# Will this change to a Trainium2 kernel pass its check?

The kernel runs 3 model parts in a row (aimv2, helium, llama1b) on the 8 cores of one Trainium2 chip. It is written with Tile and Bass and kept as a source tree under src/, which a build step joins into one file. The check builds it, runs it in the instruction-level simulator with the race detector on, and compares the outputs with a reference. The source before the change passes.

## The change

~~~diff
--- a/src/outputs.py
+++ b/src/outputs.py
@@ -4,7 +4,8 @@
 def store_middle(k, a, b, after):
     sp = k.nc.sync
     sp.keepalive_nop([sp.lower_ap(t[:]) for t in after])
-    k.exchange.store([(rows(k.outs[1], 0), b.yN[0][:]), (rows(k.outs[0], 3).rearrange("p (r c) -> p r c", c=P), a.yN[3][:])])
+    y0 = [(rows(k.outs[0], t).rearrange("p (r c) -> p r c", c=P), a.yN[t][:]) for t in (2, 3)]
+    k.exchange.store([(rows(k.outs[1], 0), b.yN[0][:]), *y0])
 def rows(out, t):
     return out[t * P : (t + 1) * P, :]
 def send_y2(k, c):
--- a/src/schedule.py
+++ b/src/schedule.py
@@ -96,25 +96,26 @@
         (products, a, b, 0, 0), (rounded, b, 0, 0), (sums, b, 0), (roots, b, 0), (products, a, b, 0, 1), (swap, b, 0, 0),
         (products, a, b, 0, 2), (rounded, b, 0, 1), (rotate, b, 0, 0), (swap, b, 0, 1), (values, b, 0), (spread, b, 0), (table, b, 0), (rotate, b, 0, 1), (own, a, b, 0),
         (warm, 4, 3),
-        (scores, b, 0, 0), (scores, b, 0, 1), (exponents, b, 0, 0), (exponents, b, 0, 1), (fold, a, 2), (send_z, a, 2), (warm, 4, 3), (divide, b, 0, 0), (weights, b, 0, 0, dve), (divide, b, 0, 1), (warm, 4, 1),
-        *mix(0, 0), (weights, b, 0, 1, dve), (warm, 4, 1), *mix(0, 1),
-        (turn, a, 3), (down, a, 3, dve, act), (a_up.squares, a, 0, act), (up, a, 0, 0), keys[0], (a_up.sums, a, 0), (a_up.roots, a, 0),
-        (a_up.activate, a, 0), (up, a, 0, 1), (send_down, a, 3), (a_up.multiply, a, 0), keys[1], (a_fold.all_rows, a, 1, act, 3), (turn, a, 0),
+        (scores, b, 0, 0), (scores, b, 0, 1), (exponents, b, 0, 0), (exponents, b, 0, 1), (fold, a, 2), (send_z, a, 2),
+        (a_up.squares, a, 0, act), (up, a, 0, 0), (divide, b, 0, 0), (weights, b, 0, 0, dve), (divide, b, 0, 1), (warm, 2, 1),
+        *mix(0, 0), (weights, b, 0, 1, dve), (warm, 2, 1), *mix(0, 1),
+        (turn, a, 3), (down, a, 3, dve, act), keys[0], (a_up.sums, a, 0), (a_up.roots, a, 0), (a_up.activate, a, 0), (up, a, 0, 1), (send_down, a, 3),
+        (a_up.multiply, a, 0),
         (h_project.run, b, 0), (l_loads.load_front, c, [b.mixb[0]]), (l_loads.load_cache, c, "k", [1], [b.mixb[0]]),
-        (sq, a, b, 1, dve), (l_enter.pick, b, c), (l_enter.send, c), (products, a, b, 1, 0), (rounded, b, 1, 0), (sums, b, 1), (roots, b, 1),
+        (sq, a, b, 1, dve), (l_enter.pick, b, c), (l_enter.send, c), (turn, a, 0), (products, a, b, 1, 0), (rounded, b, 1, 0), (sums, b, 1), (roots, b, 1),
         (products, a, b, 1, 1), (swap, b, 1, 0), (products, a, b, 1, 2), (rounded, b, 1, 1), (rotate, b, 1, 0), (swap, b, 1, 1), (values, b, 1),
-        (spread, b, 1), (table, b, 1), (rotate, b, 1, 1), (own, a, b, 1), (fold, a, 3), (send_z, a, 3), keys[2], (a_fold.all_rows, a, 2, act, 3), (outputs.store_y0, a, 1, 2),
+        (spread, b, 1), (table, b, 1), (rotate, b, 1, 1), (own, a, b, 1), (fold, a, 3), (send_z, a, 3), keys[1],
         (scores, b, 1, 0), (scores, b, 1, 1), (l_qkv.tables, c),
         (l_enter.gain, c), (l_loads.load_cache, c, "v", [0, 1], [c.xR]), (l_loads.load_back, c, [c.xR]), (exponents, b, 1, 0), (exponents, b, 1, 1),
         (l_qkv.products, c, 0), (l_enter.sums, c), (l_enter.roots, c), (l_qkv.scale_tables, c), (divide, b, 1, 0), (divide, b, 1, 1),
-        (l_qkv.products, c, 1), (l_qkv.rotate, c), (weights, b, 1, 0, act), (weights, b, 1, 1, act), keys[3],
-        (l_scores.spread, c), *mix(1, 0), *mix(1, 1), (h_project.send, b, 0), (warm, 2, 1), (l_scores.scores, c),
+        (l_qkv.products, c, 1), (l_qkv.rotate, c), (weights, b, 1, 0, act), (weights, b, 1, 1, act), keys[2], keys[3],
+        (l_scores.spread, c), *mix(1, 0), *mix(1, 1), (h_project.send, b, 0), (a_fold.all_rows, a, 1, act, 0), (outputs.store_y0, a, 1), (l_scores.scores, c),
         (l_scores.exponents, c), (sq, a, b, 2, dve), (products, a, b, 2, 0), (sums, b, 2), (roots, b, 2), (products, a, b, 2, 1), (rounded, b, 2, 0),
         (l_scores.divide, c), (products, a, b, 2, 2), (rounded, b, 2, 1), (swap, b, 2, 0), (l_mix.turn, c), (values, b, 2),
         (l_mix.values, c), (rotate, b, 2, 0), (swap, b, 2, 1), (spread, b, 2), (table, b, 2), (rotate, b, 2, 1), (own, a, b, 2), (warm, 6, 2),
         (l_mix.lift, c), (l_mix.send, c),
         (scores, b, 2, 0), (scores, b, 2, 1), (exponents, b, 2, 0), (exponents, b, 2, 1), (down, a, 0, dve, act), (send_down, a, 0),
-        (a_fold.all_rows, a, 3, act, 2), (warm, 3, 3), (divide, b, 2, 0), (weights, b, 2, 0, dve), (divide, b, 2, 1), (warm, 3, 1), *mix(2, 0),
+        (a_fold.all_rows, a, 3, act, 2), (a_fold.all_rows, a, 2, dve, 3), (warm, 1, 2), (divide, b, 2, 0), (weights, b, 2, 0, dve), (divide, b, 2, 1), (warm, 3, 1), *mix(2, 0),
         (weights, b, 2, 1, act), (warm, 3, 2), *mix(2, 1), (l_project.run, b, c), (outputs.send_y2, c), (outputs.store_middle, a, b, [c.ys]),
         (h_project.run, b, 1), (h_project.send, b, 1), (fold, a, 0), (a_fold.rows, a, 0), (a_fold.send_rows, a, 0),
         (h_project.run_first, b, 2), (h_project.run_half, b, 2, 0), (h_project.send_half, b, 0), (h_project.run_half, b, 2, 1), (h_project.send_half, b, 1),
~~~

## Review

The diff moves a_fold.all_rows calls, swaps engine and buffer arguments, drops an argument from outputs.store_y0 and alters store_middle. Starting from the hunk in src/schedule.py: what order do the surrounding calls hold before the change?

~~~text
$ cat -n src/schedule.py | sed -n '60,139p'
60	    gain = lambda lane, w, tiles: (a_up.gains, a, lane, w, tiles)
61	    scale = lambda lane, half, tiles: (h_weights.scale, b, lane, half, tiles)
62	    sq, up, sums, roots = a_up.squares, a_up.products, a_up.sums, a_up.roots
63	    activate, multiply, turn, down, send_down = a_up.activate, a_up.multiply, a_up.turn, a_down.run, a_down.send
64	    queries, keys, values = a_qkv.copy_queries, a_qkv.copy_keys, a_qkv.copy_values
65	    return [
66	        (a_qkv.gains_qk, a), (a_qkv.gains_v, a), (a_norm.diagonals, a), (a_qkv.products_qk, a),
67	        (a_qkv.products_v, a, range(6)), (queries, a, 1, 1), (keys, a), (queries, a, 2, 2),
68	        (scores, a, 1), (a_qkv.products_v, a, (6, 7)), (scores, a, 2), (scores, a, 3), (exponents, a, 1), (values, a),
69	        (queries, a, 0, 1), (scores, a, 0), (exponents, a, 2),
70	        (warm, 4, 2), (weights, a, 1), (exponents, a, 3), (warm, 5, 2), (copy, a, 1, dve), (mix, a, 1), (send_mix, a, 1),
71	        (weights, a, 2), (warm, 6, 1), (copy, a, 2, act), (exponents, a, 0), (mix, a, 2), (send_mix, a, 2),
72	        (weights, a, 3), (warm, 5, 2), (copy, a, 3, dve), (mix, a, 3), (send_mix, a, 3),
73	        (gains.turn, 4, 2), (weights, a, 0), (warm, 6, 1), (copy, a, 0, act), (warm, 4, 3),
74	        (project, a, 1), (send_x1, a, 1), gain(dve, a.wg, range(3)), (mix, a, 0),
75	        (project, a, 2), (send_x1, a, 2), gain(dve, a.wg, range(3, 8)), gain(act, a.wu, range(2)),
76	        (project, a, 3), (send_x1, a, 3), (send_mix, a, 0), (h_loads.load_front, b, [a.x1s[3]]), (l_loads.load_cache, c, "k", [0], [a.x1s[3]]), gain(dve, a.wu, range(4, 8)), gain(act, a.wu, range(2, 4)), (warm, 4, 6),
77	        (sq, a, 1, dve),
78	        (up, a, 1, 0), (sums, a, 1), (roots, a, 1), (activate, a, 1), (up, a, 1, 1), (multiply, a, 1),
79	        (turn, a, 1), (down, a, 1, dve, act), (send_down, a, 1),
80	        (sq, a, 2, dve), (up, a, 2, 0), (h_weights.twice, b), (sums, a, 2), (roots, a, 2), scale(dve, 0, range(3)), (activate, a, 2),
81	        (up, a, 2, 1), (sq, a, 3, act), scale(dve, 0, (3, 4)), (multiply, a, 2), (h_weights.angles, b, (4, 5)), (turn, a, 2),
82	        (project, a, 0), scale(dve, 0, (5, 6, 7)), scale(act, 1, (0,)), scale(dve, 1, (5, 6, 7)), (warm, 2, 1),
83	        (a_fold.run, a, 1), (a_fold.send, a, 1), scale(act, 1, (1, 2, 3)), (down, a, 2, act, act), (send_down, a, 2), scale(act, 1, (4,)),
84	        (h_weights.add_up, b, (0, 1, 2, 3, 5, 6, 7, 4)), (up, a, 3, 0), (sums, a, 3), (roots, a, 3), (activate, a, 3), (up, a, 3, 1), (send_x1, a, 0),
85	        (multiply, a, 3), (warm, 7, 1),
86	    ]
87	def helium(k, a, b, c):
88	    act, dve = k.act, k.dve
89	    scores, exponents, divide, weights, keys = h_att.scores, h_att.exponents, h_att.divide, h_att.weights, l_cache.steps(k, c)
90	    up, turn, down, send_down, fold, send_z = a_up.products, a_up.turn, a_down.run, a_down.send, a_fold.run, a_fold.send
91	    sq, products, sums, roots, rounded, spread = h_norm.squares, h_qkv.products, h_norm.sums, h_norm.roots, h_qkv.rounded, h_norm.spread
92	    swap, values, table, rotate, own = h_qkv.swap, h_qkv.values, h_norm.table, h_qkv.rotate, h_project.own_columns
93	    mix = lambda t, h: [(h_att.mix, b, t, h), (h_att.send, b, t, h)]
94	    return [
95	        (sq, a, b, 0, act), (h_loads.load_back, b, [a.zR[0]]), (l_loads.load_queries, c, [a.zR[0]]),
96	        (products, a, b, 0, 0), (rounded, b, 0, 0), (sums, b, 0), (roots, b, 0), (products, a, b, 0, 1), (swap, b, 0, 0),
97	        (products, a, b, 0, 2), (rounded, b, 0, 1), (rotate, b, 0, 0), (swap, b, 0, 1), (values, b, 0), (spread, b, 0), (table, b, 0), (rotate, b, 0, 1), (own, a, b, 0),
98	        (warm, 4, 3),
99	        (scores, b, 0, 0), (scores, b, 0, 1), (exponents, b, 0, 0), (exponents, b, 0, 1), (fold, a, 2), (send_z, a, 2), (warm, 4, 3), (divide, b, 0, 0), (weights, b, 0, 0, dve), (divide, b, 0, 1), (warm, 4, 1),
100	        *mix(0, 0), (weights, b, 0, 1, dve), (warm, 4, 1), *mix(0, 1),
101	        (turn, a, 3), (down, a, 3, dve, act), (a_up.squares, a, 0, act), (up, a, 0, 0), keys[0], (a_up.sums, a, 0), (a_up.roots, a, 0),
102	        (a_up.activate, a, 0), (up, a, 0, 1), (send_down, a, 3), (a_up.multiply, a, 0), keys[1], (a_fold.all_rows, a, 1, act, 3), (turn, a, 0),
103	        (h_project.run, b, 0), (l_loads.load_front, c, [b.mixb[0]]), (l_loads.load_cache, c, "k", [1], [b.mixb[0]]),
104	        (sq, a, b, 1, dve), (l_enter.pick, b, c), (l_enter.send, c), (products, a, b, 1, 0), (rounded, b, 1, 0), (sums, b, 1), (roots, b, 1),
105	        (products, a, b, 1, 1), (swap, b, 1, 0), (products, a, b, 1, 2), (rounded, b, 1, 1), (rotate, b, 1, 0), (swap, b, 1, 1), (values, b, 1),
106	        (spread, b, 1), (table, b, 1), (rotate, b, 1, 1), (own, a, b, 1), (fold, a, 3), (send_z, a, 3), keys[2], (a_fold.all_rows, a, 2, act, 3), (outputs.store_y0, a, 1, 2),
107	        (scores, b, 1, 0), (scores, b, 1, 1), (l_qkv.tables, c),
108	        (l_enter.gain, c), (l_loads.load_cache, c, "v", [0, 1], [c.xR]), (l_loads.load_back, c, [c.xR]), (exponents, b, 1, 0), (exponents, b, 1, 1),
109	        (l_qkv.products, c, 0), (l_enter.sums, c), (l_enter.roots, c), (l_qkv.scale_tables, c), (divide, b, 1, 0), (divide, b, 1, 1),
110	        (l_qkv.products, c, 1), (l_qkv.rotate, c), (weights, b, 1, 0, act), (weights, b, 1, 1, act), keys[3],
111	        (l_scores.spread, c), *mix(1, 0), *mix(1, 1), (h_project.send, b, 0), (warm, 2, 1), (l_scores.scores, c),
112	        (l_scores.exponents, c), (sq, a, b, 2, dve), (products, a, b, 2, 0), (sums, b, 2), (roots, b, 2), (products, a, b, 2, 1), (rounded, b, 2, 0),
113	        (l_scores.divide, c), (products, a, b, 2, 2), (rounded, b, 2, 1), (swap, b, 2, 0), (l_mix.turn, c), (values, b, 2),
114	        (l_mix.values, c), (rotate, b, 2, 0), (swap, b, 2, 1), (spread, b, 2), (table, b, 2), (rotate, b, 2, 1), (own, a, b, 2), (warm, 6, 2),
115	        (l_mix.lift, c), (l_mix.send, c),
116	        (scores, b, 2, 0), (scores, b, 2, 1), (exponents, b, 2, 0), (exponents, b, 2, 1), (down, a, 0, dve, act), (send_down, a, 0),
117	        (a_fold.all_rows, a, 3, act, 2), (warm, 3, 3), (divide, b, 2, 0), (weights, b, 2, 0, dve), (divide, b, 2, 1), (warm, 3, 1), *mix(2, 0),
118	        (weights, b, 2, 1, act), (warm, 3, 2), *mix(2, 1), (l_project.run, b, c), (outputs.send_y2, c), (outputs.store_middle, a, b, [c.ys]),
119	        (h_project.run, b, 1), (h_project.send, b, 1), (fold, a, 0), (a_fold.rows, a, 0), (a_fold.send_rows, a, 0),
120	        (h_project.run_first, b, 2), (h_project.run_half, b, 2, 0), (h_project.send_half, b, 0), (h_project.run_half, b, 2, 1), (h_project.send_half, b, 1),
121	        (outputs.close,), (outputs.store_last, a, b, c),
122	    ]
~~~

The schedule showed all_rows for tile 1 after keys[1] and tile 2 before store_y0; the change delays both and gives tile 1 a last argument of 0, and moves squares/up of tile 0 before (down, a, 3). It left open what a_fold is; what do all_rows' arguments mean in the aimv2 fold source?

~~~text
$ cat -n src/aimv2/fold.py | sed -n '1,70p'
1	from src.common import matmul
2	from src.common.arena import AIMV2, wide
3	from src.common.types import ALU, CORES, P
4	def run(k, p, t):
5	    nc, number, bank = k.nc, AIMV2.fold[t], k.bank[AIMV2.fold[t]]
6	    out = bank[:, 0:P]
7	    k.take(k.pe, number)
8	    n = k.pe.add(matmul.accumulate(nc, out, [(k.consts.ident[:], p.dnR[t][:, r, :]) for r in range(CORES)]))
9	    k.pe.over(p.dnR[t])
10	    k.dve.wait(n)
11	    p.at["folded", t] = n = k.dve.add(nc.vector.tensor_tensor(p.ys[t][:], out, p.x1f[t][:], ALU.add))
12	    k.give(n, number)
13	    k.dve.over(bank, p.x1f[t], p.ys[t])
14	def send(k, p, t):
15	    k.exchange.gather(p.zR[t - 1][:], p.ys[t][:], "R p c -> S p R c")
16	def all_rows(k, p, t, lane, number):
17	    nc, bank = k.nc, k.bank[number]
18	    out = wide(bank)[:].rearrange("p (r c) -> p r c", r=CORES)
19	    k.take(k.pe, number)
20	    for r in range(CORES):
21	        inst = nc.tensor.transpose(out[:, r, :], p.zR[t - 1][:, r, :], k.consts.ident[:])
22	    n = k.pe.add(inst)
23	    k.pe.over(p.zR[t - 1])
24	    lane.wait(n)
25	    inst = nc.scalar.copy(p.yN[t][:], out) if lane is k.act else nc.vector.tensor_copy(p.yN[t][:], out)
26	    k.give(lane.add(inst), number)
27	    lane.over(bank, p.yN[t])
28	def rows(k, p, t):
29	    nc, number, bank = k.nc, AIMV2.out[t], k.bank[AIMV2.out[t]]
30	    out = wide(bank)[:, 0:P]
31	    k.take(k.pe, number)
32	    k.pe.wait(p.at["folded", t])
33	    n = k.pe.add(nc.tensor.transpose(out, p.ys[t][:], k.consts.ident[:]))
34	    k.pe.over(p.ys[t])
35	    k.act.wait(n)
36	    k.give(k.act.add(nc.scalar.copy(p.yn[t][:], out)), number)
37	    k.act.over(bank, p.yn[t])
38	def send_rows(k, p, t):
39	    k.exchange.gather(p.yN[t][:], p.yn[t][:], "R p c -> S p R c")
~~~

The diff changes store_middle in src/outputs.py and the arguments of store_y0 in src/schedule.py. What does each of these store?

~~~text
$ cat -n src/outputs.py | sed -n '1,60p'
1	from src.common.types import P
2	def store_y0(k, a, *tiles):
3	    k.exchange.store([(rows(k.outs[0], t).rearrange("p (r c) -> p r c", c=P), a.yN[t][:]) for t in tiles])
4	def store_middle(k, a, b, after):
5	    sp = k.nc.sync
6	    sp.keepalive_nop([sp.lower_ap(t[:]) for t in after])
7	    k.exchange.store([(rows(k.outs[1], 0), b.yN[0][:]), (rows(k.outs[0], 3).rearrange("p (r c) -> p r c", c=P), a.yN[3][:])])
8	def rows(out, t):
9	    return out[t * P : (t + 1) * P, :]
10	def send_y2(k, c):
11	    k.exchange.gather(c.yN[:], c.ys[:], "R b c -> S b R c")
12	def close(k):
13	    k.exchange.close()
14	def store_last(k, a, b, c):
15	    sp = k.nc.sync
16	    early = a.mixR + a.x1R + a.dnR + a.zR + b.mixa + b.mixb + b.yN[:1] + [c.xR, c.mixR, *c.kc, c.vc, c.wo, c.wq, c.wkv, b.wo]
17	    sp.keepalive_nop([sp.lower_ap(t[:]) for t in early])
18	    last = rows(k.outs[1], 2).rearrange("p (r j c) -> p j r c", j=2, c=P)
19	    k.exchange.store([(rows(k.outs[1], 1), b.yN[1][:]), (rows(k.outs[0], 0).rearrange("p (r c) -> p r c", c=P), a.yN[0][:]),
20	                      (k.outs[2][:, :], c.yN[:]), (last[:, 0, :, :], b.halfN[0][:]), (last[:, 1, :, :], b.halfN[1][:])])
~~~

The fold lines showed that all_rows takes bank number through k.take, transposes zR[t-1] with pe, copies to yN[t] with the given lane, then gives the bank; its last argument is the bank, and store_y0 is a single exchange store. From the import in src/aimv2/fold.py line 2: how are banks placed, and what else shares them?

~~~text
$ cat -n src/common/arena.py | sed -n '1,70p'
1	from types import SimpleNamespace
2	from src.common.types import BF16, F32, P
3	SLAB = 207 * 1024
4	BANKS = 8
5	K = 1024
6	ENTRY, ENTRY_KEYS, ENTRY_END = 0, 16 * K, 24 * K
7	WEIGHTS1, WEIGHTS1_END = 24 * K, 49 * K
8	WORK1, WORK1_END = 49 * K, 88 * K
9	SOFTMAX1 = WORK1
10	HEADS1 = WORK1 + 8 * K
11	HIDDEN1, HIDDEN1_END = WORK1 + 12 * K, WORK1 + 12 * K + 7040
12	DOWN1 = WORK1_END - 11 * K
13	WEIGHTS2, WEIGHTS2_END = 88 * K, 112 * K
14	TWIN2, TWIN2_END = WEIGHTS2 + 8 * K, WEIGHTS2 + 16 * K
15	WORK2, WORK2_END = 112 * K, 132 * K
16	CONSTS, CONSTS_END = 132 * K, 136 * K
17	RECEIVE, RECEIVE_END = 136 * K, 206 * K
18	assert RECEIVE_END <= SLAB
19	AIMV2 = SimpleNamespace(
20	    rows=(0, 1, 2, 3), q=4, k=5, v=6, table=7,
21	    scores=(0, 1, 2, 3), weights=(4, 7), mix=(5, 6), project=(7, 1, 2, 3),
22	    gate=(4, 4, 6, 4), up=(5, 5, 7, 5), hidden=(0, 1), down=((6, 7), (2, 3), (2, 3), (2, 3)),
23	    fold=(2, 6, 2, 2), out=(2, 3, 3, 3),
24	)
25	HELIUM = SimpleNamespace(
26	    norm=(1, 0), raw=((6, 7), (6, 7), (4, 5)), swapped=(4, 5, 7), scores=((6, 7), (6, 7), (4, 5)), weights=(0, 1), project=(2, 5), halves=(7, 6),
27	)
28	LLAMA1B = SimpleNamespace(chain=3, qkv=2, past=2, values=2, keys=(6, 7, 4, 5))
29	class Arena:
30	    def __init__(self, nc, stack):
31	        self.nc = nc
32	        self.slab = stack.enter_context(nc.sbuf_tensor("slab", [P, SLAB // 2], BF16))
33	        self.base = nc.sbuf_base - SLAB
34	        self.bank = [stack.enter_context(nc.psum_tensor(f"bank{i}", [P, 512], F32)) for i in range(BANKS)]
35	        self.used = {}
36	    def place(self, name, shape, dtype, at, end=SLAB):
37	        size = 2 if dtype == BF16 else 4
38	        for n in shape[1:]:
39	            size *= n
40	        assert at % 64 == 0 and at + size <= end, (name, at, size, end)
41	        tensor = self.nc.alloc_sbuf_tensor_at(name, list(shape), dtype, offset=self.base + at)
42	        self.used[name] = (at, at + size)
43	        return tensor, -(-(at + size) // 64) * 64
44	    def lay(self, places, at, end, prefix=""):
45	        out = {}
46	        for name, (shape, dtype) in places.items():
47	            out[name], at = self.place(prefix + name, shape, dtype, at, end)
48	        return out, at
49	def wide(bank):
50	    return bank.bitcast(BF16)
~~~

From k.take and k.give in src/aimv2/fold.py lines 19 and 26, and k.exchange.store in src/outputs.py line 3: where are take, give, over, wait, add and the exchange's store and gather defined, and where is yN or zR allocated?

~~~text
$ grep -rnE 'def (take|give|over|wait|add|store|gather|close|drain|before)\b|yN\b|zR\b|AIMV2\.|^class ' src
src/aimv2/norm.py:6:    bank = k.bank[AIMV2.rows[t]]
src/aimv2/norm.py:14:    bank = k.bank[AIMV2.rows[t]]
src/aimv2/project.py:6:    nc, number, bank = k.nc, AIMV2.project[t], k.bank[AIMV2.project[t]]
src/aimv2/plan.py:55:    **per(TILES - 1, "zR", [P, CORES, P], BF16),
src/aimv2/plan.py:56:    **per(TILES, "yN", [P, CORES, P], BF16),
src/aimv2/plan.py:58:class Plan(Places):
src/aimv2/fold.py:5:    nc, number, bank = k.nc, AIMV2.fold[t], k.bank[AIMV2.fold[t]]
src/aimv2/fold.py:15:    k.exchange.gather(p.zR[t - 1][:], p.ys[t][:], "R p c -> S p R c")
src/aimv2/fold.py:21:        inst = nc.tensor.transpose(out[:, r, :], p.zR[t - 1][:, r, :], k.consts.ident[:])
src/aimv2/fold.py:23:    k.pe.over(p.zR[t - 1])
src/aimv2/fold.py:25:    inst = nc.scalar.copy(p.yN[t][:], out) if lane is k.act else nc.vector.tensor_copy(p.yN[t][:], out)
src/aimv2/fold.py:27:    lane.over(bank, p.yN[t])
src/aimv2/fold.py:29:    nc, number, bank = k.nc, AIMV2.out[t], k.bank[AIMV2.out[t]]
src/aimv2/fold.py:39:    k.exchange.gather(p.yN[t][:], p.yn[t][:], "R p c -> S p R c")
src/aimv2/attention.py:6:    k.take(k.pe, AIMV2.scores[t])
src/aimv2/attention.py:8:    bank = k.bank[AIMV2.scores[t]]
src/aimv2/attention.py:13:    number = AIMV2.scores[t]
src/aimv2/attention.py:16:    number = AIMV2.weights[turn_of(t) % 2]
src/aimv2/attention.py:20:    number = AIMV2.weights[turn_of(t) % 2]
src/aimv2/attention.py:23:    number = AIMV2.mix[turn_of(t) % 2]
src/aimv2/mlp_down.py:5:    nc, numbers = k.nc, AIMV2.down[t]
src/aimv2/mlp_up.py:5:GATE, UP, TURN = AIMV2.gate, AIMV2.up, AIMV2.hidden
src/aimv2/qkv.py:5:Q, K, V, TABLE = AIMV2.q, AIMV2.k, AIMV2.v, AIMV2.table
src/outputs.py:3:    k.exchange.store([(rows(k.outs[0], t).rearrange("p (r c) -> p r c", c=P), a.yN[t][:]) for t in tiles])
src/outputs.py:7:    k.exchange.store([(rows(k.outs[1], 0), b.yN[0][:]), (rows(k.outs[0], 3).rearrange("p (r c) -> p r c", c=P), a.yN[3][:])])
src/outputs.py:11:    k.exchange.gather(c.yN[:], c.ys[:], "R b c -> S b R c")
src/outputs.py:12:def close(k):
src/outputs.py:16:    early = a.mixR + a.x1R + a.dnR + a.zR + b.mixa + b.mixb + b.yN[:1] + [c.xR, c.mixR, *c.kc, c.vc, c.wo, c.wq, c.wkv, b.wo]
src/outputs.py:19:    k.exchange.store([(rows(k.outs[1], 1), b.yN[1][:]), (rows(k.outs[0], 0).rearrange("p (r c) -> p r c", c=P), a.yN[0][:]),
src/outputs.py:20:                      (k.outs[2][:, :], c.yN[:]), (last[:, 0, :, :], b.halfN[0][:]), (last[:, 1, :, :], b.halfN[1][:])])
src/schedule.py:95:        (sq, a, b, 0, act), (h_loads.load_back, b, [a.zR[0]]), (l_loads.load_queries, c, [a.zR[0]]),
src/common/arena.py:29:class Arena:
src/common/gains.py:9:class Gains:
src/common/core.py:5:class Core(Lanes):
src/common/core.py:15:    def take(self, lane, *names):
src/common/core.py:24:    def give(self, mark, *names):
src/common/stream.py:3:class Stream:
src/common/lanes.py:4:class Mark:
src/common/lanes.py:14:class Lane:
src/common/lanes.py:20:    def add(self, inst):
(58 lines in all)
~~~

The arena lines gave gate[0]=4, up[0]=5, fold[3]=2, HELIUM raw, scores and weights banks; the grep pointed take and give to src/common/core.py. From k.take in src/aimv2/fold.py line 19: do take and give wait on the previous giver's mark alone, and what does taking an occupied bank do?

~~~text
$ cat -n src/common/core.py | sed -n '1,60p'
1	from src.common.arena import Arena
2	from src.common.consts import Consts
3	from src.common.lanes import Lanes
4	from src.common.stream import Stream
5	class Core(Lanes):
6	    def __init__(self, tc, ins, outs, stack):
7	        super().__init__(tc)
8	        self.nc, self.ins, self.outs = tc.nc, ins, outs
9	        self.arena = Arena(tc.nc, stack)
10	        self.bank = self.arena.bank
11	        self.consts = Consts(self.arena, self.touched)
12	        self.stream = Stream(tc)
13	        self.exchange = None
14	        self.held, self.busy = {}, set()
15	    def take(self, lane, *names):
16	        self.wait_for(lane, *names)
17	        for name in names:
18	            if isinstance(name, int):
19	                assert name not in self.busy, f"bank {name} is still in use"
20	                self.busy.add(name)
21	    def wait_for(self, lane, *names):
22	        assert not self.busy & set(names), f"of banks {names} one is still in use"
23	        lane.wait(*(self.held.get(name) for name in names))
24	    def give(self, mark, *names):
25	        for name in names:
26	            self.held[name] = mark
27	            self.busy.discard(name)
28	        return mark
~~~

The grep pointed Lane.add to src/common/lanes.py line 20, used as k.pe.add in src/aimv2/fold.py line 22. How do add, wait and over order accesses?

~~~text
$ cat -n src/common/lanes.py | sed -n '1,75p'
1	from contextlib import contextmanager
2	from dataclasses import dataclass
3	@dataclass(frozen=True)
4	class Mark:
5	    lane: "Lane"
6	    section: int
7	    n: int
8	def flat(marks):
9	    for m in marks:
10	        if isinstance(m, tuple):
11	            yield from flat(m)
12	        elif m is not None:
13	            yield m
14	class Lane:
15	    def __init__(self, tc, engine, name):
16	        self.engine, self.sem = engine, tc.alloc_semaphore(name)
17	        self.n, self.section, self.done = 0, 0, None
18	    def begin(self, section, done):
19	        self.n, self.section, self.done = 0, section, done
20	    def add(self, inst):
21	        inst.then_inc(self.sem, 1)
22	        self.n += 1
23	        return Mark(self, self.section, self.n)
24	    def wait(self, *marks):
25	        last = {}
26	        for m in flat(marks):
27	            if m.section == self.section and m.n > last.get(m.lane.sem.num, m).n - 1:
28	                last[m.lane.sem.num] = m
29	        for m in last.values():
30	            self.engine.wait_ge(m.lane.sem, m.n)
31	    def over(self, *tensors):
32	        self.done.setdefault((self.sem, self.n), []).extend(t[:] for t in tensors)
33	class Lanes:
34	    def __init__(self, tc):
35	        nc = tc.nc
36	        self.tc, self.sections = tc, 0
37	        self.touched = {}
38	        self.pe = Lane(tc, nc.tensor, "pe")
39	        self.act = Lane(tc, nc.scalar, "act")
40	        self.dve = Lane(tc, nc.vector, "dve")
41	        self.pool = Lane(tc, nc.gpsimd, "pool")
42	        self.all = (self.pe, self.act, self.dve, self.pool)
43	    @contextmanager
44	    def section(self, name):
45	        self.sections += 1
46	        self.touched.clear()
47	        done = {}
48	        for lane in self.all:
49	            lane.begin(self.sections, done)
50	        with self.tc.tile_critical(name=name, done=done):
51	            yield
52	            for lane in self.all:
53	                if lane.n:
54	                    lane.over(*self.touched.values())
~~~

The grep pointed to src/aimv2/plan.py lines 55 and 56, where zR and yN are declared. Where in the slab do yN[1], yN[2] and zR lie, and which other tensors of src/aimv2/plan.py share those bytes?

~~~text
$ cat -n src/aimv2/plan.py | sed -n '1,80p'
1	from src.aimv2.config import HIDDEN, KT, PARTS, STEP, TILES, TOKENS
2	from src.common import arena
3	from src.common.places import Places, per
4	from src.common.types import BF16, CORES, F32, P
5	ENTRY = {
6	    **per(TILES, "x", [P, KT * P], BF16),
7	    **per(2, "junk", [P, KT * P], BF16),
8	    "diag": ([P, 2, TILES, P], BF16),
9	    "table": ([P, TOKENS], F32),
10	}
11	TURNED = {"hT": ([P, KT, TOKENS], BF16)}
12	SQUARES = per(TILES, "sq", [P, KT, P], BF16)
13	WEIGHTS = {
14	    **per(PARTS, "w1", [P, 2, STEP, P], BF16),
15	    "w1v": ([P, KT, P], BF16),
16	    "wo": ([P, KT, P], BF16),
17	    "wg": ([P, KT, HIDDEN], BF16),
18	    "wu": ([P, KT, HIDDEN], BF16),
19	    "wd": ([P, 3, KT * P], BF16),
20	}
21	SOFTMAX = {**per(TILES, "P", [P, TOKENS], BF16), **per(TILES, "PT", [P, TILES, P], BF16)}
22	HEADS = {
23	    "qT": ([P, TOKENS], BF16),
24	    "kT": ([P, TOKENS], BF16),
25	    "v": ([P, TILES, P], BF16),
26	}
27	ROWS = {
28	    **per(2, "tanh", [P, HIDDEN], F32),
29	    **per(2, "gate", [P, HIDDEN], F32),
30	    **per(2, "hid", [P, HIDDEN], BF16),
31	}
32	WORK = {
33	    "xs": ([P, TILES, P], BF16),
34	    **per(TILES, "mixs", [P, P], BF16),
35	    **per(TILES, "x1f", [P, P], F32),
36	    **per(TILES, "x1s", [P, P], BF16),
37	    **per(TILES, "ys", [P, P], BF16),
38	    **per(TILES, "yn", [P, P], BF16),
39	    "ssq": ([P, TILES], F32),
40	    "r": ([P, TILES], F32),
41	    "high": ([P, TILES], BF16),
42	    "low": ([P, TILES], F32),
43	    **per(TILES, "nmax", [P, 1], F32),
44	    **per(TILES, "rsum", [P, 1], F32),
45	    **per(TILES, "rinv", [P, 1], F32),
46	    **per(TILES, "mean", [P, 1], F32),
47	    **per(TILES, "rh", [P, 1], F32),
48	    **per(TILES, "c", [P, 1], F32),
49	}
50	DOWN = {**per(TILES, "dns", [P, KT, P], BF16), **per(TILES, "hidT", [P, 3, P], BF16)}
51	RECEIVE = {
52	    **per(TILES, "mixR", [P, CORES, P], BF16),
53	    **per(TILES, "x1R", [P, CORES, P], BF16),
54	    **per(TILES, "dnR", [P, CORES, P], BF16),
55	    **per(TILES - 1, "zR", [P, CORES, P], BF16),
56	    **per(TILES, "yN", [P, CORES, P], BF16),
57	}
58	class Plan(Places):
59	    def __init__(self, arena_):
60	        super().__init__(arena_, "a_")
61	        self.at = {}
62	        self.lay(ENTRY, arena.ENTRY, arena.ENTRY_KEYS)
63	        self.lay(TURNED, arena.ENTRY_KEYS, arena.ENTRY_END)
64	        self.lay(SQUARES, arena.ENTRY_KEYS, arena.ENTRY_END)
65	        self.lay(WEIGHTS, arena.WEIGHTS1, arena.WEIGHTS1_END)
66	        self.lay(SOFTMAX, arena.SOFTMAX1, arena.HEADS1)
67	        self.lay(HEADS, arena.HEADS1, arena.HIDDEN1)
68	        self.lay(ROWS, arena.HIDDEN1, arena.HIDDEN1_END)
69	        self.lay(WORK, arena.HIDDEN1_END, arena.DOWN1)
70	        self.lay(DOWN, arena.DOWN1, arena.WORK1_END)
71	        self.receive_end = self.receive(RECEIVE, arena.RECEIVE, arena.RECEIVE_END)
~~~

core.py showed take asserts that the integer bank is not busy and waits on the last give's mark, and lanes.py showed that marks of another section are dropped; plan.py gave yN no overlap inside its own receive area. From take in src/common/core.py line 15: which banks does each helium-phase step take and give?

~~~text
$ grep -rnE 'k\.(take|give|wait_for|held|busy)|^def (run|turn|products|mix|weights|scores|steps|spread|table|sums|roots)' src/helium
src/helium/norm.py:8:    k.take(lane, ("sq", t % 2))
src/helium/norm.py:11:def sums(k, b, t):
src/helium/norm.py:13:    k.give(n, ("sq", t % 2))
src/helium/norm.py:14:def roots(k, b, t):
src/helium/norm.py:16:def spread(k, b, t):
src/helium/norm.py:22:def table(k, b, t):
src/helium/norm.py:24:    k.take(k.pe, number)
src/helium/project.py:12:def run_first(k, b, t):
src/helium/project.py:13:    k.take(k.pe, *HALVES)
src/helium/project.py:21:def run_half(k, b, t, j):
src/helium/project.py:27:    k.give(k.act.add(k.nc.scalar.copy(b.half[j][:], out)), number)
src/helium/project.py:33:def run(k, b, t):
src/helium/project.py:36:    k.take(k.pe, number)
src/helium/project.py:45:    b.at["projected", t] = k.give(k.act.add(nc.scalar.copy(b.ys[t][:], out)), number)
src/helium/attention.py:7:def scores(k, b, t, h):
src/helium/attention.py:10:    k.take(k.pe, number)
src/helium/attention.py:17:    k.take(k.act, ("P", slot(t, h)))
src/helium/attention.py:24:def weights(k, b, t, h, lane):
src/helium/attention.py:27:    k.give(n, ("P", s))
src/helium/attention.py:28:    k.take(lane, ("PT", s))
src/helium/attention.py:30:def mix(k, b, t, h):
src/helium/attention.py:34:    k.give(n, ("PT", s))
src/helium/attention.py:36:    k.give(k.act.add(k.nc.scalar.copy((b.mixsa, b.mixsb)[h][t][:], bank[:, 0:P])), number)
src/helium/weights.py:5:    k.take(lane, "gains2")
src/helium/weights.py:31:        k.take(k.pe, number)
src/helium/weights.py:39:        k.give(n, number, "angles")
src/helium/qkv.py:7:def products(k, a, b, t, part):
src/helium/qkv.py:11:        k.take(k.pe, RAW[t][part])
src/helium/qkv.py:26:        k.take(k.act, ("qkb", t % 2))
src/helium/qkv.py:32:    k.take(k.pe, number)
src/helium/qkv.py:35:    b.at["swapped", t, part] = k.give(mark, ("qkb", t % 2))
src/helium/qkv.py:48:    k.take(dve, ("turned", part), "angles")
src/helium/qkv.py:51:    k.give(mark, raw)
src/helium/qkv.py:55:    b.at["half turned", t, part] = k.give(mark, swapped)
src/helium/qkv.py:65:        k.give(mark, number)
src/helium/qkv.py:67:    b.at["rotated", t] = k.give(mark, ("turned", part))
~~~

The helium lines showed takes and gives by name number, with mix giving after its act copy, but the grep did not show which bank norm and weights use. From HELIUM.norm and LLAMA1B.chain in src/common/arena.py lines 26 and 28: who names banks 0 to 3, where is chain taken and given, and where are warm and store defined?

~~~text
$ grep -rnE '(LLAMA1B|HELIUM)\.|CHAIN|chain|def (warm|store|steps)|TURN\[|NORM|k\.(take|give)\(.*(TURN|GATE|UP|PAST|QKV|VALUES|KEYS)' src
src/aimv2/mlp_up.py:28:    p.at["summed", t] = norms.sums(k, TURN[turn_of(t) % 2], p.sq[t], STAT, p.at["squared", t])
src/aimv2/mlp_up.py:30:    n = norms.root(k, TURN[turn_of(t) % 2], p.mean[t], p.rh[t], 4 * EPS, p.at["summed", t])
src/aimv2/mlp_up.py:45:    p.at["gated", t] = k.give(n, GATE[t], ("tanh", i))
src/aimv2/mlp_up.py:56:    k.give(n, UP[t], ("gate", i))
src/aimv2/mlp_up.py:61:        number = TURN[(i + j) % 2]
src/outputs.py:2:def store_y0(k, a, *tiles):
src/outputs.py:4:def store_middle(k, a, b, after):
src/outputs.py:14:def store_last(k, a, b, c):
src/common/warm.py:1:def warm(k, number, n):
src/common/arena.py:28:LLAMA1B = SimpleNamespace(chain=3, qkv=2, past=2, values=2, keys=(6, 7, 4, 5))
src/common/exchange.py:22:    def store(self, pairs):
src/llama1b/mix.py:4:BANK, MIX = LLAMA1B.chain, LLAMA1B.values
src/llama1b/project.py:4:BANK = LLAMA1B.chain
src/llama1b/enter.py:5:BANK = LLAMA1B.chain
src/llama1b/cache.py:4:BANKS = LLAMA1B.keys
src/llama1b/cache.py:20:def steps(k, c):
src/llama1b/scores.py:5:TURN, PASTS, NEW = LLAMA1B.chain, LLAMA1B.past, LLAMA1B.chain
src/llama1b/scores.py:9:    k.take(pe, TURN)
src/llama1b/scores.py:31:    c.at["spread"] = k.give(tuple(done), TURN)
src/llama1b/scores.py:35:    k.take(pe, PASTS, NEW)
src/llama1b/scores.py:57:    c.at["powered"] = k.give(n, PASTS, NEW)
src/llama1b/qkv.py:5:BANK = LLAMA1B.qkv
src/helium/norm.py:12:    b.at["summed", t] = n = norms.sums(k, HELIUM.norm[t % 2], b.sq[t % 2], STAT, b.at["squared", t])
src/helium/norm.py:15:    b.at["rooted", t] = norms.root(k, HELIUM.norm[t % 2], b.mean[t], b.r[t], EPS, b.at["summed", t])
src/helium/norm.py:23:    number = HELIUM.norm[t % 2]
src/helium/project.py:5:HALVES = HELIUM.halves
src/helium/project.py:34:    nc, number = k.nc, HELIUM.project[t]
src/helium/attention.py:8:    nc, number, i, keys = k.nc, HELIUM.scores[t][h], t * HEADS + h, (t + 1) * P
src/helium/attention.py:16:    number, i, keys = HELIUM.scores[t][h], t * HEADS + h, (t + 1) * P
src/helium/attention.py:25:    number, i, keys, s = HELIUM.weights[h], t * HEADS + h, (t + 1) * P, slot(t, h)
src/helium/attention.py:31:    number, i, s = HELIUM.scores[t][h], t * HEADS + h, slot(t, h)
src/helium/qkv.py:5:RAW, SWAPPED = HELIUM.raw, HELIUM.swapped
src/helium/qkv.py:63:        number = HELIUM.norm[t % 2]
~~~

The grep showed chain taken and given in src/llama1b/scores.py lines 9, 31, 35 and 57, warm taking a bank number first in src/common/warm.py line 1, and store at src/common/exchange.py line 22. Open hazards: bank 0, bank 3, and the three-part store. How does store wait for its sources, and does it count its parts?

~~~text
$ cat -n src/common/exchange.py | sed -n '1,60p'
1	from contextlib import contextmanager
2	from concourse import mybir
3	from src.common.types import CORES, EVERYONE
4	NODE = 128
5	class Exchange:
6	    def __init__(self, tc, handle):
7	        self.tc, self.cc = tc, handle
8	        self.free = list(handle.sems)
9	        self.sent, self.count, self.sources = self.free.pop(0), 0, []
10	    def broadcast(self, received, sent, **pattern):
11	        sem = self.free.pop(0)
12	        inc = self.cc.remote_dma_broadcast_einops(received, sent, remote_sem=sem, local_sem=self.sent, **pattern)
13	        self.count += self.tc.nc.gpsimd.remote_dma_broadcast_local_sem_inc
14	        self.sources.append(sent)
15	        self.cc.wait_inc(sem, inc, acquire=[received])
16	    def gather(self, received, sent, pattern):
17	        self.broadcast(received, sent, repeat=pattern)
18	    def scatter(self, received, sent, pattern):
19	        self.broadcast(received, sent, rearrange=pattern)
20	    def close(self):
21	        self.cc.wait_inc(self.sent, self.count, acquire_for_writing=self.sources, block_collective=True)
22	    def store(self, pairs):
23	        for arm in self.tc.SwitchCoreId([mybir.EngineType.SP], n=NODE):
24	            if arm.logical % CORES == 0:
25	                for dst, src in pairs:
26	                    self.tc.nc.sync.dma_start(dst, src)
27	@contextmanager
28	def opened(tc, buffers, count):
29	    with tc.collective(replica_groups=EVERYONE, shared_outs=[b[:] for b in buffers], sems=count) as handle:
30	        yield Exchange(tc, handle)
~~~

The store lines showed one sync dma_start per pair on a core with logical number divisible by CORES and no count of parts. Bank 3 stays open, as the chain of src/llama1b/mix.py line 4 is used just ahead of all_rows of tile 2 on dve. Does lift give that bank back before it, and with a mark that covers its reader?

~~~text
$ cat -n src/llama1b/mix.py | sed -n '1,60p'
1	from src.common.arena import LLAMA1B, wide
2	from src.common.types import P
3	from src.llama1b.config import HEAD, HEADS, PAST, QUARTERS, ROWS, SEQS, TILES
4	BANK, MIX = LLAMA1B.chain, LLAMA1B.values
5	def turn(k, c):
6	    nc, pe, dve = k.nc, k.pe, k.dve
7	    bank, ident = k.bank[BANK], k.consts.ident
8	    k.take(pe, BANK)
9	    pe.wait(c.at["weighed"])
10	    past = wide(bank)[:, 0 : TILES * ROWS].rearrange("p (t c) -> p t c", t=TILES)
11	    own = wide(bank)[0:SEQS, TILES * ROWS : (TILES + 1) * ROWS]
12	    for t in range(TILES):
13	        nc.tensor.transpose(past[:, t, :], c.weights[:, t * P : (t + 1) * P], ident[0:ROWS, 0:ROWS])
14	    n = pe.add(nc.tensor.transpose(own, c.weights[:, PAST:], ident[0:ROWS, 0:ROWS]))
15	    pe.over(c.weights)
16	    dve.wait(n)
17	    k.take(dve, "llama tables")
18	    blocks = c.ownT[:].rearrange("b g (q x) -> b g q x", q=4)[:, :, :, 0:HEADS]
19	    dve.add(nc.vector.tensor_copy(blocks, own.rearrange("b (g q h) -> b g q h", g=QUARTERS, q=4)))
20	    c.at["weights turned"] = k.give(dve.add(nc.vector.tensor_copy(c.weightsT[:], past)), BANK)
21	    dve.over(bank, c.ownT, c.weightsT)
22	def values(k, c):
23	    nc, pe, act = k.nc, k.pe, k.act
24	    mix = k.bank[MIX]
25	    block = lambda g: slice(g * HEAD, (g + 1) * HEAD)
26	    k.take(pe, MIX)
27	    pe.wait(c.at["weights turned"], c.at["vnew"])
28	    for g in range(QUARTERS):
29	        nc.tensor.matmul(mix[:, block(g)], c.ownT[:, g, :], c.vnew[:], start=g == 0, stop=False)
30	    for b in range(SEQS):
31	        g, q = divmod(b, 4)
32	        for t in range(TILES):
33	            weights = c.weightsT[:, t, b * HEADS : (b + 1) * HEADS]
34	            last = g == QUARTERS - 1 and t == TILES - 1
35	            inst = nc.tensor.matmul(mix[32 * q : 32 * q + HEADS, block(g)], weights, c.vc[:, b, t, :], start=False, stop=last)
36	    n = pe.add(inst)
37	    pe.over(c.vnew, c.ownT, c.weightsT, c.vc)
38	    act.wait(n)
39	    src = mix[:, 0 : QUARTERS * HEAD].rearrange("p (g e) -> p g e", g=QUARTERS)
40	    c.at["mixed"] = k.give(act.add(nc.scalar.copy(c.mixq[:], src)), MIX)
41	    act.over(mix, c.mixq)
42	def lift(k, c):
43	    nc, pe, act = k.nc, k.pe, k.act
44	    bank = k.bank[BANK]
45	    k.take(pe, BANK)
46	    pe.wait(c.at["mixed"])
47	    out = bank[:, 0 : 2 * SEQS].rearrange("p (i g q) -> p i g q", i=2, g=QUARTERS)
48	    for s in range(2):
49	        for g in range(QUARTERS):
50	            dst = out[s * HEAD : (s + 1) * HEAD, :, g, :]
51	            inst = nc.tensor.matmul(dst, c.mixq[:, g, :], k.consts.select[:, s, :, :], start=g == 0, stop=g == QUARTERS - 1)
52	    n = pe.add(inst)
53	    pe.over(c.mixq)
54	    act.wait(n)
55	    k.give(act.add(nc.scalar.copy(c.mixs[:], bank[:, 0 : 2 * SEQS].rearrange("p (h b) -> p h b", h=2))), BANK)
56	    act.over(bank, c.mixs)
57	def send(k, c):
58	    k.exchange.gather(c.mixR[:], c.mixs[:], "R p h b -> S p R h b")
~~~

src/llama1b/mix.py lines 45 and 55 show that lift takes bank 3 and gives it with the mark of its own act copy, so the dve all_rows of tile 2 finds it free. Bank 0 and the store remain to be weighed. Does the check agree that the moved steps stay ordered?

## Verdict

1. The change delays all_rows of tiles 1 and 2, puts them on banks 0 (act) and 3 (dve), moves tile 2's output into store_middle, starts a_up squares and gate products of tile 0 earlier, and shifts keys, turn and warm.
2. Bank 3: lift takes it and gives it with its act copy's mark (src/llama1b/mix.py:45-55). all_rows takes it on pe, where Lane.wait drops a mark of another section (src/common/lanes.py:27), and gives the dve copy's mark (src/aimv2/fold.py:19-26, src/common/core.py:15-28). A later warm was not opened, but likely follows pe's wait on dve in divide and weights.
3. Bank 0: HELIUM.norm[1] and weights[0] use it before; all_rows comes after mix(1,1). A busy bank would trip the assert in core.py:22. src/helium/norm.py and attention.py were not read in full, so this is open, likely free.
4. Bank 4 is gate[0], held from the early up to activate (src/aimv2/mlp_up.py:45); the diff drops warm on bank 4 there, and scores[0] is on 6 and 7. Unread bodies leave this likely safe.
5. Store: src/common/exchange.py:22-26 issues one DMA per pair without a count; both lanes register yN through over (fold.py:27, src/common/lanes.py:31-32). Tiles 0 to 3 are each still stored once.
6. The heaviest risk, a bank reused while held or unread, likely comes out clean: passes.

Forecast: passes.

## The check

~~~text
tile_stack_aimv2_helium_llama1b.py: 45 modules, 1687 lines
Relative error of output 0 in the simulator: 3.684e-03
Relative error of output 1 in the simulator: 6.046e-03
Relative error of output 2 in the simulator: 7.653e-03
1 passed
~~~

## What the pass rests on

The run passed with relative errors up to 7.653e-03, so the moved steps stayed ordered. The change makes dve the reader of bank 3 for tile 2, guarded by lane.wait(n) in src/aimv2/fold.py line 24. From (down, a, 0, dve, act) just ahead in the schedule: which pe mark has dve waited for before that copy?

~~~text
$ cat -n src/aimv2/mlp_down.py | sed -n '1,40p'
1	from src.aimv2.config import HID
2	from src.common.arena import AIMV2
3	from src.common.types import P
4	def run(k, p, t, *lanes):
5	    nc, numbers = k.nc, AIMV2.down[t]
6	    k.take(k.pe, *numbers)
7	    for j, (_, w) in enumerate(HID):
8	        k.pe.wait(p.at["turned", t, j])
9	        for g, number in enumerate(numbers):
10	            for i in range(4):
11	                c, one = (4 * g + i) * P, dict(start=i == j == 0, stop=i == 3 and j == len(HID) - 1)
12	                inst = nc.tensor.matmul(k.bank[number][:, i * P : (i + 1) * P], p.wd[0:w, j, c : c + P], p.hidT[t][0:w, j, :], **one)
13	            if one["stop"]:
14	                lane = lanes[g]
15	                copy = nc.scalar.copy if lane is k.act else nc.vector.tensor_copy
16	                lane.wait(k.pe.add(inst))
17	                slices = k.bank[number][:].rearrange("p (i c) -> p i c", i=4)
18	                k.give(lane.add(copy(p.dns[t][:, 4 * g : 4 * g + 4, :], slices)), number)
19	                lane.over(k.bank[number], p.dns[t])
20	    k.pe.over(p.wd, p.hidT[t])
21	def send(k, p, t):
22	    k.exchange.scatter(p.dnR[t][:], p.dns[t][:], "R p S c -> S p R c")
~~~

src/aimv2/mlp_down.py takes its banks from AIMV2.down; after the all_rows of tile 2 on dve come (warm, 1, 2) and then the divide and weights steps. From (exponents, b, 2, 1) and (divide, b, 2, 0) around the new all_rows in the schedule: what runs there?

~~~text
$ cat -n src/helium/attention.py | sed -n '1,40p'
1	from src.common import attention
2	from src.common.arena import HELIUM
3	from src.common.types import P
4	from src.helium.config import HEADS
5	def slot(t, h):
6	    return (t * HEADS + h) % 4
7	def scores(k, b, t, h):
8	    nc, number, i, keys = k.nc, HELIUM.scores[t][h], t * HEADS + h, (t + 1) * P
9	    bank = k.bank[number]
10	    k.take(k.pe, number)
11	    k.pe.wait(b.at["rotated", t])
12	    nc.tensor.matmul(bank[:, 0:keys], b.qkT[:, h, t * P : keys], b.qkT[:, HEADS, 0:keys], start=True, stop=False)
13	    b.at["scored", i] = k.pe.add(nc.tensor.matmul(bank[:, t * P : keys], k.consts.ident[:], k.consts.causal[:], start=False, stop=True))
14	    k.pe.over(b.qkT, bank)
15	def exponents(k, b, t, h):
16	    number, i, keys = HELIUM.scores[t][h], t * HEADS + h, (t + 1) * P
17	    k.take(k.act, ("P", slot(t, h)))
18	    scale = (b.rq[t], b.at["scale", t], b.shift[i])
19	    b.at["powered", i] = attention.exponents(k, number, keys, b.nmax[i], b.P[slot(t, h)], b.rsum[i], b.at["scored", i], scale)
20	    k.act.over(b.rq[t])
21	def divide(k, b, t, h):
22	    i = t * HEADS + h
23	    b.at["divided", i] = attention.divide(k, (t + 1) * P, b.P[slot(t, h)], b.rsum[i], b.rinv[i], b.at["powered", i])
24	def weights(k, b, t, h, lane):
25	    number, i, keys, s = HELIUM.weights[h], t * HEADS + h, (t + 1) * P, slot(t, h)
26	    n = attention.turn(k, number, keys, b.P[s], b.at.get(("divided", i)))
27	    k.give(n, ("P", s))
28	    k.take(lane, ("PT", s))
29	    b.at["copied", i] = attention.copy(k, number, keys, b.PT[s], n, lane)
30	def mix(k, b, t, h):
31	    number, i, s = HELIUM.scores[t][h], t * HEADS + h, slot(t, h)
32	    bank = k.bank[number]
33	    n = attention.mix(k, number, (t + 1) * P, b.v, b.PT[s], b.at["copied", i], b.at["scaled", t])
34	    k.give(n, ("PT", s))
35	    k.act.wait(n)
36	    k.give(k.act.add(k.nc.scalar.copy((b.mixsa, b.mixsb)[h][t][:], bank[:, 0:P])), number)
37	    k.act.over(bank, (b.mixsa, b.mixsb)[h][t])
38	def send(k, b, t, h):
39	    k.exchange.gather((b.mixa, b.mixb)[h][t][:], (b.mixsa, b.mixsb)[h][t][:], "R p c -> S p R c")
~~~

The copy's guard against pe is an explicit wait inside one tile_critical block, per src/common/lanes.py line 50. From the messages of the race detector and of the read check: where in the libraries is each named, so that the failing of a lost wait can be told apart?

~~~text
$ grep -rnE 'potentially conflicting|RaceCondition|uninitialized' lib/concourse
(library or docs, not printed)
~~~

The grep pointed to lib/concourse/race_detector.pyi lines 41-54, which name a RaceCondition class and a PsumBankConflict subclass of it; the message texts were not shown. src/aimv2/mlp_down.py line 16 shows dve waits for the mark of its own half of down, earlier than the transposes of tile 2. Does redirecting the fold wait to act leave the new dve copy unordered?

The change makes dve the reader of bank 3 for tile 2. lane.wait(n) in src/aimv2/fold.py line 24 makes that dve copy wait for the last of pe's transposes into the bank. With k.act.wait(n) the act copies of tiles 1 and 3 keep their wait, but the dve copy of tile 2 keeps no wait on n. The dve copy should then read bank 3 while pe may still write it, which the race detector should report as a race between pe and dve.

~~~diff
--- a/src/aimv2/fold.py
+++ b/src/aimv2/fold.py
@@ -21,7 +21,7 @@
         inst = nc.tensor.transpose(out[:, r, :], p.zR[t - 1][:, r, :], k.consts.ident[:])
     n = k.pe.add(inst)
     k.pe.over(p.zR[t - 1])
-    lane.wait(n)
+    k.act.wait(n)
     inst = nc.scalar.copy(p.yN[t][:], out) if lane is k.act else nc.vector.tensor_copy(p.yN[t][:], out)
     k.give(lane.add(inst), number)
     lane.over(bank, p.yN[t])
~~~

Data race: the build likely succeeds, then the simulator stops with a RaceCondition, likely a PsumBankConflict, on bank 3 between a pe transpose from src/aimv2/fold.py line 21 and the dve tensor_copy of line 25.

~~~text
tile_stack_aimv2_helium_llama1b.py: 45 modules, 1687 lines
E   concourse.bass_interp.WorkerRaceCondition: Worker process crashed during simulation: 1 (exit code 1), 2 (exit code 1), 3 (exit code 1), 4 (exit code 1), 5 (exit code 1), 6 (exit code 1), 7 (exit code 1), 8 (exit code 1)
E   Worker 1 raised bass_rust.PsumBankConflict: PSUM bank conflict (core 0): DVE READ(bank3) and the earlier PE WRITE(bank3) both use PSUM bank 3, partitions 0-31, and nothing orders them: the earlier instruction is PE instruction #847 and engine DVE is only synchronized with PE instructions through #827. Two engines may not access one 2048-byte PSUM bank within the same 32-partition quadrant at the same time, reads included and whether or not their bytes overlap (here partitions 0-127 on PE and 0-127 on DVE): the bank is one single-ported RAM per partition and the hardware does not arbitrate. On trn2 the NEFF runs to completion and NRT reports TRAINIUM_NC_ERROR_TYPE_PSUM_COLLISION (NRT_EXEC_COMPLETED_WITH_ERR, code 1004), a colliding read can return corrupted data and a colliding Activation or DVE write is mostly dropped; measured for every pairing of a PE write, an Activation read or write and a DVE read or write in one block, clean across quadrants and across banks. Order the two with a semaphore wait, or put them on different banks. (neuron-cc's scheduler fences such pairs, in a 
E   Prior Instruction I-2393 :  PE Matmult out=[dt.bfloat16@bank3_set+896:[[1024, 128], [1, 128]]] in=[dt.bfloat16@timed_kernel/ident_94_set:[[128, 128], [1, 128]], dt.bfloat16@timed_kernel/a_zR1_214_set+896:[[1024, 128], [1, 128]]] start_tensor_calc=True stop_tensor_calc=True is_transpose=True tile_size=(128, 128) tile_position=(0, 0)  update:S[pe]++1 layer=timed_kernel
E   Current Instruction I-2395 : DVE TensorCopy wait:S[act]>=92 out=[dt.bfloat16@timed_kernel/a_yN2_218_set:[[1024, 128], [1, 1024]]] in=[dt.bfloat16@bank3_set:[[1024, 128], [1, 1024]]]  update:S[dve]++1 layer=timed_kernel
E   Prior WRITE AP: PhysicalAccessPattern(ap=[[1024, 128], [1, 128]], offset=896, dtype=dt.bfloat16, dynamic_ap_info=None, memref='bank3', memsetref='bank3_set', shape_register=None, bass_ap=None)
E   Current READ AP: PhysicalAccessPattern(ap=[[1024, 128], [1, 1024]], offset=0, dtype=dt.bfloat16, dynamic_ap_info=None, memref='bank3', memsetref='bank3_set', shape_register=None, bass_ap=None)
E   Prior Instruction Traceback:
E     File "test_sim_stack_aimv2_helium_llama1b.py", line 1161, in test_tile_stack_aimv2_helium_llama1b
E       _rtest()
E     File "test_sim_stack_aimv2_helium_llama1b.py", line 867, in test_tile_stack_aimv2_helium_llama1b
E       _ret = tile_stack_aimv2_helium_llama1b_kernel(tc, ins, outs)
E     File "src/main.py:14, in tile_stack_aimv2_helium_llama1b_kernel
E       schedule__run(tc, ins, outs)
E     File "src/schedule.py:41, in schedule__run
E       common_play__play(k, "helium", schedule__helium(k, a, b, c))
E     File "src/common/play.py:17, in common_play__play
E       flush()
E     File "src/common/play.py:10, in flush
E       fn(k, *args)
E     File "src/aimv2/fold.py:21, in aimv2_fold__all_rows
E       inst = nc.tensor.transpose(out[:, r, :], p.zR[t - 1][:, r, :], k.consts.ident[:])
E   Current Instruction Traceback:
E     File "test_sim_stack_aimv2_helium_llama1b.py", line 1161, in test_tile_stack_aimv2_helium_llama1b
E       _rtest()
E     File "test_sim_stack_aimv2_helium_llama1b.py", line 867, in test_tile_stack_aimv2_helium_llama1b
E       _ret = tile_stack_aimv2_helium_llama1b_kernel(tc, ins, outs)
E     File "src/main.py:14, in tile_stack_aimv2_helium_llama1b_kernel
E       schedule__run(tc, ins, outs)
E     File "src/schedule.py:41, in schedule__run
E       common_play__play(k, "helium", schedule__helium(k, a, b, c))
E     File "src/common/play.py:17, in common_play__play
E       flush()
E     File "src/common/play.py:10, in flush
E       fn(k, *args)
E     File "src/aimv2/fold.py:25, in aimv2_fold__all_rows
E       inst = nc.scalar.copy(p.yN[t][:], out) if lane is k.act else nc.vector.tensor_copy(p.yN[t][:], out)
E   (The other workers' errors are in this exception's `raised`, and on stderr.)
1 failed
~~~

## Why

The changed kernel passed with tile 2's output copied out of bank 3 by dve. In src/aimv2/fold.py, all_rows has pe transpose zR[1] into that bank, and lane.wait(n) on line 24 makes the copying lane wait for the mark of pe's last transpose before line 25 copies to yN[2]. When that wait was put on act instead, Worker 1 raised PsumBankConflict: the DVE TensorCopy read bank 3 while DVE was synchronized with PE only through #827, and the conflicting PE transpose was #847. The runs do not isolate the move of tile 1 to bank 0, the earlier gate products on bank 4, or the three-part store.

In these runs, all_rows held where the lane that copied was the lane that waited for pe's mark, and failed where act waited while dve copied.

Read before the verdict: src/schedule.py:60-139, src/aimv2/fold.py:1-70, src/outputs.py:1-60, src/common/arena.py:1-70, src/common/core.py:1-60, src/common/lanes.py:1-75, src/aimv2/plan.py:1-80, src/common/exchange.py:1-60, src/llama1b/mix.py:1-60.
